# Will this change to a Trainium2 kernel pass its check?

The kernel runs 3 model parts in a row (wan, longf, mobilellm) on the 8 cores of one Trainium2 chip. It is written with Tile and Bass and kept as a source tree under src/, which a build step joins into one file. The check builds it, runs it in the instruction-level simulator with the race detector on, and compares the outputs with a reference. The source before the change passes.

## The change

~~~diff
--- a/src/schedule.py
+++ b/src/schedule.py
@@ -38,8 +38,6 @@
     consts.build(kit)
     begin(kit)
     norm.measure(kit)
-    norm.run(kit)
-    norm.rope_tables(kit)
     qkv.queries(kit)
     qkv.keys(kit)
     qkv.values(kit)
--- a/src/wan/norm.py
+++ b/src/wan/norm.py
@@ -45,51 +45,54 @@
             s.finish(dve, sb["x_half1"])
             s.finish(act, sb["ln_stat"], sb["eps6"])
             s.finish(s.pe, sb["heat"], kit.ps[1])
-def run(kit):
-    nc, sb = kit.nc, kit.sb
-    with section(kit, "wan norm turned") as s:
-        pe, dve, act = s.pe, s.dve, s.act
-        turned, emptied = {}, {}
-        def turn(b, k):
-            j = 12 * b + k
-            p = kit.bank16(j % 4)[:, 0:256]
-            if j >= 4:
-                pe.after(*emptied[j - 4])
-            for a in range(2):
-                last = nc.tensor.transpose(p[:, a * 128:(a + 1) * 128], tile(kit, 2 * b + a)[:, k * 128:(k + 1) * 128], sb["ident"][:])
-            turned[j] = pe.did(last)
-        def modulate(b, k):
-            j = 12 * b + k
-            p, out = kit.bank16(j % 4)[:, 0:256], sb[f"h_t{b}"][:, k, :]
-            scale, shift = sb["mod"][:, 12 + k:13 + k], sb["mod"][:, k:k + 1]
-            line = act if k % 5 in (0, 2) else dve
-            line.after(pe, turned[j])
-            if line is dve:
-                n = dve.did(nc.vector.tensor_scalar(out=out, in0=p, scalar1=scale, scalar2=shift, op0=ALU.mult, op1=ALU.add))
-            else:
-                n = act.did(nc.scalar.activation(out, p, ACT.Identity, scale=scale, bias=shift))
-            emptied[j] = (line, n)
-            if k >= C.KT - 4:
-                s.finish(line, sb[f"h_t{b}"])
+class Turned:
+    def __init__(self, kit, s):
+        self.kit, self.s, self.turned, self.emptied = kit, s, {}, {}
+    def begin(self):
+        kit, s = self.kit, self.s
         warm(kit, s, 4, 14)
         ready = mod.apply_first(kit, s, kit.bank(7)[:, 0:24])
-        act.after(dve, ready)
-        dve.after(dve, ready)
-        s.refill(dve, ready, "w_cq1")
-        for k in range(3):
-            turn(0, k)
-        for j in range(24):
-            modulate(j // 12, j % 12)
-            if j + 3 < 24:
-                turn((j + 3) // 12, (j + 3) % 12)
-        s.finish(pe, sb["x_half0"], sb["x_half1"], sb["ident"], sb["halves"], sb["mod_a_rows"], sb["heat"], kit.ps[2])
-        s.finish(dve, sb["mod"], sb["vecs"], kit.ps[0], kit.ps[1], kit.ps[3])
-        s.finish(act, kit.ps[1], kit.ps[0])
-def rope_tables(kit):
+        s.act.after(s.dve, ready)
+        s.dve.after(s.dve, ready)
+        s.refill(s.dve, ready, "w_cq1")
+    def psum(self, b, k):
+        return self.kit.bank16(4 * b + k % 4)[:, 0:256]
+    def turn(self, b, k):
+        kit, pe = self.kit, self.s.pe
+        if k >= 4:
+            pe.after(*self.emptied[b, k - 4])
+        for a in range(2):
+            last = kit.nc.tensor.transpose(self.psum(b, k)[:, a * 128:(a + 1) * 128], tile(kit, 2 * b + a)[:, k * 128:(k + 1) * 128], kit.sb["ident"][:])
+        self.turned[b, k] = pe.did(last)
+    def modulate(self, b, k):
+        nc, sb, line, p = self.kit.nc, self.kit.sb, self.s.act if k % 5 in (0, 2) else self.s.dve, self.psum(b, k)
+        scale, shift, out = sb["mod"][:, 12 + k:13 + k], sb["mod"][:, k:k + 1], sb[f"h_t{b}"][:, k, :]
+        line.after(self.s.pe, self.turned[b, k])
+        if line is self.s.dve:
+            n = line.did(nc.vector.tensor_scalar(out=out, in0=p, scalar1=scale, scalar2=shift, op0=ALU.mult, op1=ALU.add))
+        else:
+            n = line.did(nc.scalar.activation(out, p, ACT.Identity, scale=scale, bias=shift))
+        self.emptied[b, k] = (line, n)
+        self.s.touch(line, 4 * b + k % 4)
+    def run(self, b, ahead, step):
+        for k in range(C.KT + ahead):
+            if k < C.KT:
+                self.turn(b, k)
+                step()
+            if k >= ahead:
+                self.modulate(b, k - ahead)
+    def wait(self, b):
+        for line in (self.s.act, self.s.dve):
+            self.s.pe.after(line, max(n for (tiles, _), (by, n) in self.emptied.items() if tiles == b and by is line))
+    def finish(self):
+        s, sb = self.s, self.kit.sb
+        s.finish(s.pe, sb["x_half0"], sb["x_half1"], sb["ident"], sb["halves"], sb["mod_a_rows"], sb["heat"])
+        s.finish(s.dve, sb["mod"], sb["vecs"], sb["h_t0"], sb["h_t1"])
+        s.finish(s.act, sb["h_t0"], sb["h_t1"])
+def rope_tables(kit, s):
     nc, sb = kit.nc, kit.sb
-    with section(kit, "wan rotary tables") as s:
-        for a in range(2):
-            s.dve.did(nc.vector.tensor_copy(sb["cos2"][:, :, :, a], sb["cos"][:]))
-            s.dve.did(nc.vector.tensor_scalar(out=sb["sin2"][:, :, :, a], in0=sb["sin"][:], scalar1=-1.0 if a == 0 else 1.0, scalar2=None, op0=ALU.mult))
-        s.finish(s.dve, sb["cos"], sb["sin"], sb["cos2"], sb["sin2"])
+    for a in range(2):
+        s.dve.did(nc.vector.tensor_copy(sb["cos2"][:, :, :, a], sb["cos"][:]))
+        s.dve.did(nc.vector.tensor_scalar(out=sb["sin2"][:, :, :, a], in0=sb["sin"][:], scalar1=-1.0 if a == 0 else 1.0, scalar2=None, op0=ALU.mult))
+    s.finish(s.dve, sb["cos"], sb["sin"])
 
--- a/src/wan/qkv.py
+++ b/src/wan/qkv.py
@@ -2,14 +2,15 @@
 from src.common.exchange import gather, swap
 from src.common.lines import section
 from src.common.norms import rsqrt
-from src.wan import config as C, memkv, mod
+from src.wan import config as C, memkv, mod, norm
 from src.wan.bias import bias_row
 QUERIES, KEYS = 0, 1
-def project(kit, s, name, i, psum):
+def project(kit, s, name, i, psum, step=lambda k: None):
     w = [s.weights(f"w_{name}{j}") for j in range(2)] if i == 0 else [kit.stream.get(f"w_{name}{j}") for j in range(2)]
     if name != "v":
         bias_row(kit, psum, f"b_{name}")
     for k in range(C.KT):
+        step(k)
         h = kit.sb[f"h_t{i // 2}"][:, k, i % 2 * 128:i % 2 * 128 + 128]
         last = kit.nc.tensor.matmul(psum, lhsT=h, rhs=w[k // 6][:, k % 6, :], start=name == "v" and k == 0, stop=k == C.KT - 1)
     n = s.pe.did(last)
@@ -19,15 +20,16 @@
         if name != "v":
             s.refill(upto="w_cq1")
     return n
-def rotate(kit, s, which, i, psum, gain):
+def rotate(kit, s, which, i, psum, gain, n=None):
     nc, sb, dve, act = kit.nc, kit.sb, s.dve, s.act
     at = 4 * which + i
-    act.after(s.pe)
+    act.after(s.pe, n)
     act.after(act)
     act.did(nc.scalar.activation(sb["square"][:, 0:C.G], psum, ACT.Square, accum_out=sb["ssq"][:, at:at + 1]))
     dve.after(act)
     raw = sb["raw"][:, i % 2, :]
-    free = dve.did(nc.vector.tensor_tensor(out=raw, in0=psum, in1=sb[gain][:], op=ALU.mult))
+    dve.did(nc.vector.tensor_tensor(out=raw, in0=psum, in1=sb[gain][:], op=ALU.mult))
+    s.touch(dve, i)
     pairs = lambda x: x.rearrange("p (h f a) -> p h f a", h=3, a=2)
     cos = sb["cos2"][:, i, :, :].unsqueeze(1).to_broadcast([128, 3, 64, 2])
     dve.after(dve)
@@ -38,21 +40,40 @@
         dve.did(nc.vector.tensor_tensor(out=pairs(b)[:, :, :, x], in0=pairs(raw)[:, :, :, 1 - x], in1=sin, op=ALU.mult))
     dve.after(dve)
     dve.did(nc.vector.tensor_tensor(out=sb["rot"][:, which, i, :], in0=a, in1=b, op=ALU.add))
-    return free
 def rotated(kit, s, name, which, gain):
-    sb, free = kit.sb, {}
     for i in range(C.TILES):
-        p = kit.bank(2 * which + i % 2)[:, 0:C.G]
-        if i >= 2:
-            s.pe.after(s.dve, free[i - 2])
+        p = kit.bank(i)[:, 0:C.G]
         project(kit, s, name, i, p)
-        free[i] = rotate(kit, s, which, i, p, gain)
+        rotate(kit, s, which, i, p, gain)
+    rotated_all(kit, s, gain)
+def rotated_all(kit, s, gain):
+    sb = kit.sb
     s.finish(s.pe, sb["h_t0"], sb["h_t1"], sb["ones_sq"], sb["brow_g"])
     s.finish(s.act, sb["square"], sb["ssq"])
-    s.finish(s.dve, sb["raw"], sb["rope_a"], sb["rope_b"], sb["rot"], sb[gain], sb["cos2"], sb["sin2"], kit.ps[which])
+    s.finish(s.dve, sb["raw"], sb["rope_a"], sb["rope_b"], sb["rot"], sb[gain], sb["cos2"], sb["sin2"])
 def queries(kit):
     with section(kit, "wan queries") as s:
-        rotated(kit, s, "q", QUERIES, "g_q")
+        tiles, at, left = norm.Turned(kit, s), [kit.bank(i)[:, 0:C.G] for i in range(C.TILES)], iter(range(C.KT))
+        def turn(k):
+            if k % 2 == 0 and (j := next(left, None)) is not None:
+                tiles.turn(1, j)
+                tiles.modulate(1, j)
+        tiles.begin()
+        tiles.run(0, 3, lambda: None)
+        for _ in range(2):
+            turn(0)
+        tiles.wait(0)
+        project(kit, s, "q", 0, at[0], turn)
+        project(kit, s, "q", 1, at[1], turn)
+        norm.rope_tables(kit, s)
+        rotate(kit, s, QUERIES, 0, at[0], "g_q", s.pe.n - 1)
+        rotate(kit, s, QUERIES, 1, at[1], "g_q")
+        tiles.wait(1)
+        for i in range(2, C.TILES):
+            project(kit, s, "q", i, at[i])
+            rotate(kit, s, QUERIES, i, at[i], "g_q")
+        tiles.finish()
+        rotated_all(kit, s, "g_q")
 def keys(kit):
     nc, sb = kit.nc, kit.sb
     with gather(kit, [(sb["sum_rows"][:], sb["sum_row"][:]), mod.rows(kit, "mod_b")], "R p f -> S (R p) f"):
@@ -61,11 +82,11 @@
             rotated(kit, s, "k", KEYS, "g_k")
             memkv.keys(kit, s, kit.bank(7)[:, 0:C.G], ready)
             mod.second(kit, s, kit.bank(5)[:, 0:24], 0)
-            p = kit.bank(0)[0:9, 0:128]
+            p = kit.bank(4)[0:9, 0:128]
             s.pe.after(s.act)
             s.dve.after(s.pe, s.pe.did(nc.tensor.transpose(p, sb["ssq"][:], sb["ident_f"][:])))
             s.dve.did(nc.vector.tensor_copy(sb["sum_row"][:], p))
-            s.finish(s.dve, sb["sum_row"], kit.ps[0])
+            s.finish(s.dve, sb["sum_row"], kit.ps[2])
             mod.second(kit, s, kit.bank(5)[:, 0:24], 1)
             mod.second_out(kit, s, kit.bank(5)[:, 0:24], kit.bank(6)[0:12, 0:256])
             s.finish(s.pe, sb["ssq"], sb["ident_f"], sb["ident"])
~~~

## Review

The diff moves the body of norm.run into a class Turned in src/wan/norm.py and lets it run inside section "wan queries". It uses s.touch, s.finish, s.refill and pe.after. What does the code before and around the hunk of src/wan/norm.py hold and finish, and which helper names does it import?

~~~text
$ cat -n src/wan/norm.py | sed -n '1,60p'
1	from src.common.base import ACT, ALU, EXP_SET
2	from src.common.lines import section
3	from src.common.norms import moments, normalize, rsqrt, stats
4	from src.common.warm import warm
5	from src.wan import config as C, mod
6	from src.wan.tokens import half
7	def load(kit, s, piece, engine, pid):
8	    x = kit.sb[f"x_half{piece}"]
9	    s.load(f"load_x{piece}", x, half(x, kit.ins["wan_x"], pid % 2, 2 * piece, 2), engine)
10	def load_rope(kit, s, engine, pid):
11	    for name in ("cos", "sin"):
12	        s.load("load_d", kit.sb[name], half(kit.sb[name], kit.ins[f"wan_{name}"], pid % 2, 0, 4), engine)
13	def tile(kit, i):
14	    return kit.sb[f"x_half{i // 2}"][:, i % 2, :]
15	def measure(kit):
16	    nc, sb = kit.nc, kit.sb
17	    with mod.spread_first(kit):
18	        with section(kit, "wan modulation a, norm") as s:
19	            act, dve = s.act, s.dve
20	            st = [sb["ln_stat"][:, 21 * i:21 * i + 21] for i in range(C.TILES)]
21	            ends = {}
22	            def look(i):
23	                for c in range(3):
24	                    stats(s, tile(kit, i), st[i], c, 3)
25	                moments(s, st[i], 3)
26	                act.after(dve)
27	                rsqrt(s, st[i][:, 20:21], st[i][:, 19:20], "eps6")
28	                ends[i] = act.n
29	            def divide(i):
30	                dve.after(act, ends[i])
31	                normalize(s, tile(kit, i), tile(kit, i), st[i][:, 18:19], st[i][:, 20:21])
32	            mod.vectors(kit, s)
33	            nc.scalar.preload_act_table_set(EXP_SET)
34	            warm(kit, s, 2, 8)
35	            look(0)
36	            look(1)
37	            mod.first(kit, s)
38	            divide(0)
39	            divide(1)
40	            s.finish(dve, sb["x_half0"])
41	            look(2)
42	            look(3)
43	            divide(2)
44	            divide(3)
45	            s.finish(dve, sb["x_half1"])
46	            s.finish(act, sb["ln_stat"], sb["eps6"])
47	            s.finish(s.pe, sb["heat"], kit.ps[1])
48	def run(kit):
49	    nc, sb = kit.nc, kit.sb
50	    with section(kit, "wan norm turned") as s:
51	        pe, dve, act = s.pe, s.dve, s.act
52	        turned, emptied = {}, {}
53	        def turn(b, k):
54	            j = 12 * b + k
55	            p = kit.bank16(j % 4)[:, 0:256]
56	            if j >= 4:
57	                pe.after(*emptied[j - 4])
58	            for a in range(2):
59	                last = nc.tensor.transpose(p[:, a * 128:(a + 1) * 128], tile(kit, 2 * b + a)[:, k * 128:(k + 1) * 128], sb["ident"][:])
60	            turned[j] = pe.did(last)
~~~

src/wan/norm.py lines 1-60 import section from src.common.lines and warm, mod and rsqrt; run opens its own section, and turn waits on emptied before reusing one of banks 0-3. The lines did not show what finish or touch do. src/common/lines.py is named in the import: does s define touch, after, did, finish, refill and n, and what does each wait on or release?

~~~text
$ cat -n src/common/lines.py | sed -n '1,80p'
1	from contextlib import contextmanager
2	class Line:
3	    def __init__(self, engine, sem):
4	        self.engine, self.sem, self.n = engine, sem, 0
5	    def did(self, inst, by=1):
6	        inst.then_inc(self.sem, by)
7	        self.n += by
8	        return self.n
9	    def after(self, line, n=None):
10	        self.engine.wait_ge(line.sem, line.n if n is None else n)
11	class Section:
12	    def __init__(self, kit):
13	        nc, sem = kit.nc, kit.sems
14	        self.kit, self.done, self.loaded, self.read, self.groups, self.touched, self.recent = kit, {}, {}, {}, {}, {}, []
15	        self.pe, self.dve, self.act = Line(nc.tensor, sem["pe"]), Line(nc.vector, sem["dve"]), Line(nc.scalar, sem["act"])
16	        self.pool, self.sp = Line(nc.gpsimd, sem["pool"]), Line(nc.sync, sem["sp"])
17	    def finish(self, line, *tensors, n=None):
18	        self.done.setdefault((line.sem, line.n if n is None else n), []).extend(t[:] for t in tensors)
19	    def claim(self, line, *tensors):
20	        line.engine.clobber_nop([line.engine.lower_ap(t[:]) for t in tensors])
21	    def touch(self, line, *banks):
22	        for bank in banks:
23	            self.touched[line.sem, bank // 2] = line.n
24	    def load(self, group, tensor, parts, engine=None, reads=()):
25	        engine = engine or self.kit.nc.sync
26	        sem = self.kit.sems[group]
27	        entry = self.groups.setdefault(group, [sem, 0, []])
28	        for dst, src in parts:
29	            engine.dma_start(out=dst, in_=src).then_inc(sem, 16)
30	            entry[1] += 16
31	        entry[2] += [tensor, *reads]
32	    def weights(self, name, line=None):
33	        stream = self.kit.stream
34	        slot = stream.slot(name)
35	        if slot in self.loaded:
36	            (line or self.pe).engine.wait_ge(stream.sems[slot], self.loaded[slot])
37	        return stream.get(name)
38	    def drop(self, name, line=None, n=None, hold=False):
39	        stream, line = self.kit.stream, line or self.pe
40	        self.read[stream.slot(name)] = (line, line.n if n is None else n)
41	        stream.release(name)
42	        if not hold:
43	            self.refill()
44	    def release(self, name):
45	        self.kit.stream.release(name)
46	    def refill(self, line=None, n=None, upto=None, pace=None):
47	        stream = self.kit.stream
48	        if line:
49	            self.sp.after(line, n)
50	        while (slot := stream.free(upto)) is not None:
51	            if slot in self.read:
52	                self.sp.after(*self.read[slot])
53	            if pace and len(self.recent) >= pace:
54	                self.sp.engine.wait_ge(*self.recent[-pace])
55	            self.loaded[slot] = stream.issue(self.loaded.get(slot, 0))
56	            self.recent.append((stream.sems[slot], self.loaded[slot]))
57	    def prefetch(self, count):
58	        stream = self.kit.stream
59	        for _ in range(count):
60	            slot = stream.free(None)
61	            self.loaded[slot] = stream.issue()
62	    def keep(self, *names, line=None):
63	        stream, line = self.kit.stream, line or self.pe
64	        for name in names:
65	            self.read[stream.slot(name)] = (line, line.n)
66	    def close(self):
67	        stream = self.kit.stream
68	        for slot, (line, n) in self.read.items():
69	            if slot not in self.loaded:
70	                self.finish(line, stream.slots[slot], n=n)
71	        for (sem, pair), n in self.touched.items():
72	            self.done.setdefault((sem, n), []).append(self.kit.ps[pair][:])
73	        for line in (self.pe, self.dve, self.act, self.pool, self.sp):
74	            if line.n:
75	                self.done.setdefault((line.sem, line.n), [])
76	        for sem, n, tensors in self.groups.values():
77	            self.done.setdefault((sem, n), []).extend(t[:] for t in tensors)
78	        for slot, n in self.loaded.items():
79	            self.done.setdefault((stream.sems[slot], n), []).append(stream.slots[slot][:])
80	@contextmanager
~~~

src/common/lines.py lines 17-23 and 66-79 show that finish puts tensors into done under the line's count at the call or a given n, touch records the line's count per semaphore and PSUM pair (bank // 2), and close adds the touched pairs to done. The section manager itself starts at line 80. How does it release what done holds?

~~~text
$ cat -n src/common/lines.py | sed -n '80,140p'
80	@contextmanager
81	def section(kit, name):
82	    s = Section(kit)
83	    with kit.tc.tile_critical(name=name, done=s.done):
84	        yield s
85	        s.close()
~~~

src/common/lines.py lines 66-79 release a touched pair at the count that its last touch recorded, per semaphore. The diff changes the users in src/wan/qkv.py: project, rotate, rotated, queries and keys. What do the old lines 1-80 do with psum banks, semaphores and weights, and which readers of bank 0 to 7 lie in section queries and section keys?

~~~text
$ cat -n src/wan/qkv.py | sed -n '1,80p'
1	from src.common.base import ACT, ALU
2	from src.common.exchange import gather, swap
3	from src.common.lines import section
4	from src.common.norms import rsqrt
5	from src.wan import config as C, memkv, mod
6	from src.wan.bias import bias_row
7	QUERIES, KEYS = 0, 1
8	def project(kit, s, name, i, psum):
9	    w = [s.weights(f"w_{name}{j}") for j in range(2)] if i == 0 else [kit.stream.get(f"w_{name}{j}") for j in range(2)]
10	    if name != "v":
11	        bias_row(kit, psum, f"b_{name}")
12	    for k in range(C.KT):
13	        h = kit.sb[f"h_t{i // 2}"][:, k, i % 2 * 128:i % 2 * 128 + 128]
14	        last = kit.nc.tensor.matmul(psum, lhsT=h, rhs=w[k // 6][:, k % 6, :], start=name == "v" and k == 0, stop=k == C.KT - 1)
15	    n = s.pe.did(last)
16	    if i == C.TILES - 1:
17	        s.drop(f"w_{name}0", hold=True)
18	        s.drop(f"w_{name}1", hold=True)
19	        if name != "v":
20	            s.refill(upto="w_cq1")
21	    return n
22	def rotate(kit, s, which, i, psum, gain):
23	    nc, sb, dve, act = kit.nc, kit.sb, s.dve, s.act
24	    at = 4 * which + i
25	    act.after(s.pe)
26	    act.after(act)
27	    act.did(nc.scalar.activation(sb["square"][:, 0:C.G], psum, ACT.Square, accum_out=sb["ssq"][:, at:at + 1]))
28	    dve.after(act)
29	    raw = sb["raw"][:, i % 2, :]
30	    free = dve.did(nc.vector.tensor_tensor(out=raw, in0=psum, in1=sb[gain][:], op=ALU.mult))
31	    pairs = lambda x: x.rearrange("p (h f a) -> p h f a", h=3, a=2)
32	    cos = sb["cos2"][:, i, :, :].unsqueeze(1).to_broadcast([128, 3, 64, 2])
33	    dve.after(dve)
34	    a, b = sb["rope_a"][:, i % 2, :], sb["rope_b"][:, i % 2, :]
35	    dve.did(nc.vector.tensor_tensor(out=pairs(a), in0=pairs(raw), in1=cos, op=ALU.mult))
36	    for x in range(2):
37	        sin = sb["sin2"][:, i, :, x].unsqueeze(1).to_broadcast([128, 3, 64])
38	        dve.did(nc.vector.tensor_tensor(out=pairs(b)[:, :, :, x], in0=pairs(raw)[:, :, :, 1 - x], in1=sin, op=ALU.mult))
39	    dve.after(dve)
40	    dve.did(nc.vector.tensor_tensor(out=sb["rot"][:, which, i, :], in0=a, in1=b, op=ALU.add))
41	    return free
42	def rotated(kit, s, name, which, gain):
43	    sb, free = kit.sb, {}
44	    for i in range(C.TILES):
45	        p = kit.bank(2 * which + i % 2)[:, 0:C.G]
46	        if i >= 2:
47	            s.pe.after(s.dve, free[i - 2])
48	        project(kit, s, name, i, p)
49	        free[i] = rotate(kit, s, which, i, p, gain)
50	    s.finish(s.pe, sb["h_t0"], sb["h_t1"], sb["ones_sq"], sb["brow_g"])
51	    s.finish(s.act, sb["square"], sb["ssq"])
52	    s.finish(s.dve, sb["raw"], sb["rope_a"], sb["rope_b"], sb["rot"], sb[gain], sb["cos2"], sb["sin2"], kit.ps[which])
53	def queries(kit):
54	    with section(kit, "wan queries") as s:
55	        rotated(kit, s, "q", QUERIES, "g_q")
56	def keys(kit):
57	    nc, sb = kit.nc, kit.sb
58	    with gather(kit, [(sb["sum_rows"][:], sb["sum_row"][:]), mod.rows(kit, "mod_b")], "R p f -> S (R p) f"):
59	        with section(kit, "wan keys") as s:
60	            ready = memkv.turn_memory(kit, s)
61	            rotated(kit, s, "k", KEYS, "g_k")
62	            memkv.keys(kit, s, kit.bank(7)[:, 0:C.G], ready)
63	            mod.second(kit, s, kit.bank(5)[:, 0:24], 0)
64	            p = kit.bank(0)[0:9, 0:128]
65	            s.pe.after(s.act)
66	            s.dve.after(s.pe, s.pe.did(nc.tensor.transpose(p, sb["ssq"][:], sb["ident_f"][:])))
67	            s.dve.did(nc.vector.tensor_copy(sb["sum_row"][:], p))
68	            s.finish(s.dve, sb["sum_row"], kit.ps[0])
69	            mod.second(kit, s, kit.bank(5)[:, 0:24], 1)
70	            mod.second_out(kit, s, kit.bank(5)[:, 0:24], kit.bank(6)[0:12, 0:256])
71	            s.finish(s.pe, sb["ssq"], sb["ident_f"], sb["ident"])
72	def diagonal(kit, s, out, column):
73	    return s.dve.did(kit.nc.vector.tensor_scalar(out=out, in0=kit.sb["ident"][:], scalar1=column, scalar2=None, op0=ALU.mult))
74	def feature_major(kit, s, which, name, banks, ready, free=()):
75	    nc, sb, (pe, dve, act), out_of = kit.nc, kit.sb, (s.pe, s.dve, s.act), []
76	    for h in range(C.HEADS):
77	        p = kit.bank(banks[h])
78	        if h < len(free) and free[h]:
79	            pe.after(*free[h])
80	        for i in range(C.TILES):
~~~

src/common/lines.py lines 81-85 show tile_critical with done as the boundary. src/wan/qkv.py lines 45-52 and 61-70 show old keys on banks 2 and 3, bank 0 for the ssq transpose. Open hazards: x_half0/1 bytes now live with cos2, raw, rope_a, rot; bank 4 against memkv; ps[2] released early; slots refilled inside queries. Which lines in src/wan name these tiles?

~~~text
$ grep -rnE 'x_half|rope_[ab]\b|"raw"|"rot"|cos2|h_t[01]|"heat"|"square"|mod_a_rows|"halves"|brow_g|sum_row\b' src/wan
src/wan/norm.py:8:    x = kit.sb[f"x_half{piece}"]
src/wan/norm.py:14:    return kit.sb[f"x_half{i // 2}"][:, i % 2, :]
src/wan/norm.py:40:            s.finish(dve, sb["x_half0"])
src/wan/norm.py:45:            s.finish(dve, sb["x_half1"])
src/wan/norm.py:47:            s.finish(s.pe, sb["heat"], kit.ps[1])
src/wan/norm.py:85:        s.finish(pe, sb["x_half0"], sb["x_half1"], sb["ident"], sb["halves"], sb["mod_a_rows"], sb["heat"], kit.ps[2])
src/wan/norm.py:92:            s.dve.did(nc.vector.tensor_copy(sb["cos2"][:, :, :, a], sb["cos"][:]))
src/wan/norm.py:94:        s.finish(s.dve, sb["cos"], sb["sin"], sb["cos2"], sb["sin2"])
src/wan/bias.py:5:    s.load("load_k", sb["brow_g"], [(sb["brow_g"][row:row + 1, col:col + 384], ins[f"wan_{name}"][:].unsqueeze(0)) for name, (row, col) in GROUPED.items()])
src/wan/bias.py:20:        rhs = kit.sb["brow_g"][row:row + 1, col + lo:col + lo + n]
src/wan/query.py:16:        squared.append(act.did(nc.scalar.activation(sb["square"][:, 0:512], kit.bank(c), ACT.Square, accum_out=sb["cq"][:, c:c + 1])))
src/wan/query.py:40:    s.finish(act, sb["square"], sb["eps6"])
src/wan/cross.py:104:        s.finish(s.pe, sb["memkv_all"], sb["p2"], sb["p2_t"], sb["heat"], *(sb[f"q2_t{c}"] for c in range(3)))
src/wan/cross_output.py:49:            s.finish(pe, *(sb[f"cmix{c}"] for c in range(3)), sb["x2_h"], sb["ident"], sb["heat"])
src/wan/plan.py:7:    ("mod_a", [128, 12], F32, "w_mod", "w_mod"), ("mod_a_row", [12, 1, 128], F32, "w_mod", "w_ln"), ("mod_a_rows", [96, 1, 128], F32, "w_mod", "w_ln"),
src/wan/plan.py:14:    ("brow", [128, D], BF, "w_attn", "w_cq"), ("brow_g", [128, 768], BF, "w_mod", "w_qkv"),
src/wan/plan.py:17:    *((f"x_half{j}", [128, 2, D], BF, "w_mod", "w_ln") for j in range(2)), ("ln_stat", [128, 84], F32, "w_ln", "w_ln"), *((f"h_t{b}", [128, KT, 256], BF, "w_ln", "w_qkv") for b in range(2)),
src/wan/plan.py:19:    ("cos2", [128, TILES, 64, 2], BF, "w_ln", "w_qkv"), ("sin2", [128, TILES, 64, 2], BF, "w_ln", "w_qkv"),
src/wan/plan.py:20:    ("raw", [128, 2, G], BF, "w_qkv", "w_qkv"), ("rope_a", [128, 2, G], BF, "w_qkv", "w_qkv"), ("rope_b", [128, 2, G], BF, "w_qkv", "w_qkv"),
src/wan/plan.py:21:    ("rot", [128, 2, TILES, G], BF, "w_qkv", "w_qkv"), ("square", [128, 512], BF, "w_qkv", "w_cq"),
src/wan/plan.py:22:    ("ssq", [128, 9], F32, "w_qkv", "w_qkv"), ("sum_row", [9, 128], F32, "w_qkv", "w_qkv"), ("sum_rows", [72, 128], F32, "w_qkv", "w_qkv"),
src/wan/mod.py:32:    return s.pe.did(kit.nc.tensor.matmul(psum, lhsT=rows, rhs=kit.sb["halves"][:], start=True, stop=True))
src/wan/mod.py:61:    add_up(kit, s, sb["mod_a_rows"][:, 0, :], psum)
src/wan/mod.py:81:    s.finish(s.pe, sb["halves"], sb["mod_b_rows"])
src/wan/memkv.py:31:    n = s.act.did(nc.scalar.activation(sb["square"][:, 0:C.G], psum, ACT.Square, accum_out=sb["ssq"][:, 8:9]))
src/wan/memkv.py:32:    s.finish(s.act, sb["square"], sb["ssq"], kit.ps[3])
src/wan/qkv.py:27:    act.did(nc.scalar.activation(sb["square"][:, 0:C.G], psum, ACT.Square, accum_out=sb["ssq"][:, at:at + 1]))
src/wan/qkv.py:29:    raw = sb["raw"][:, i % 2, :]
src/wan/qkv.py:32:    cos = sb["cos2"][:, i, :, :].unsqueeze(1).to_broadcast([128, 3, 64, 2])
src/wan/qkv.py:34:    a, b = sb["rope_a"][:, i % 2, :], sb["rope_b"][:, i % 2, :]
src/wan/qkv.py:40:    dve.did(nc.vector.tensor_tensor(out=sb["rot"][:, which, i, :], in0=a, in1=b, op=ALU.add))
src/wan/qkv.py:50:    s.finish(s.pe, sb["h_t0"], sb["h_t1"], sb["ones_sq"], sb["brow_g"])
src/wan/qkv.py:51:    s.finish(s.act, sb["square"], sb["ssq"])
src/wan/qkv.py:52:    s.finish(s.dve, sb["raw"], sb["rope_a"], sb["rope_b"], sb["rot"], sb[gain], sb["cos2"], sb["sin2"], kit.ps[which])
src/wan/qkv.py:58:    with gather(kit, [(sb["sum_rows"][:], sb["sum_row"][:]), mod.rows(kit, "mod_b")], "R p f -> S (R p) f"):
src/wan/qkv.py:67:            s.dve.did(nc.vector.tensor_copy(sb["sum_row"][:], p))
src/wan/qkv.py:68:            s.finish(s.dve, sb["sum_row"], kit.ps[0])
src/wan/qkv.py:83:            last = nc.tensor.matmul(p[:, i * 128:(i + 1) * 128], lhsT=sb["rot"][:, which, i, h * 128:(h + 1) * 128], rhs=sb["diag8"][:, 4 * which + i, :], start=True, stop=True)
src/wan/qkv.py:127:            s.finish(pe, sb["h_t0"], sb["h_t1"], sb["ones_sq"], sb["brow_g"], sb["mem_t"], sb["rot"], sb["sum_rows"], sb["pick"], sb["ident"], sb["mk"], *kit.ps)
~~~

The diff drops kit.ps[2] from the finish in src/wan/norm.py and moves the ssq transpose to bank 4 beside mod.second on bank 5. Which lines in src touch a PSUM bank or the pair list kit.ps, and in which functions of mod do they lie?

~~~text
$ grep -rnE 'kit\.bank|kit\.ps\[|\.touch\(|def (warm|bank|bank16|turn_memory|keys|second|second_out|apply_first|bias_row|vectors|first)\b' src
src/wan/down.py:15:    matmuls(kit, s, 1, 1, [kit.bank(4)[:, 0:384]], [s.weights("w_down1_0")], ((0, 0, AHEAD),))
src/wan/down.py:17:    s.finish(s.pe, kit.sb["hid"], kit.ps[2])
src/wan/down.py:23:            banks = [kit.bank(4 * half + c)[:, 0:384] for c in range(2)]
src/wan/down.py:30:                s.finish(line, sb[f"part{half}"], kit.ps[2 * half])
src/wan/down.py:38:        self.banks = [kit.bank(4 * half + 2 + c)[:, 0:384] for c in range(2)]
src/wan/down.py:52:        self.s.touch(dve, 4 * self.half + 2 + c)
src/wan/norm.py:47:            s.finish(s.pe, sb["heat"], kit.ps[1])
src/wan/norm.py:55:            p = kit.bank16(j % 4)[:, 0:256]
src/wan/norm.py:63:            p, out = kit.bank16(j % 4)[:, 0:256], sb[f"h_t{b}"][:, k, :]
src/wan/norm.py:75:        ready = mod.apply_first(kit, s, kit.bank(7)[:, 0:24])
src/wan/norm.py:85:        s.finish(pe, sb["x_half0"], sb["x_half1"], sb["ident"], sb["halves"], sb["mod_a_rows"], sb["heat"], kit.ps[2])
src/wan/norm.py:86:        s.finish(dve, sb["mod"], sb["vecs"], kit.ps[0], kit.ps[1], kit.ps[3])
src/wan/norm.py:87:        s.finish(act, kit.ps[1], kit.ps[0])
src/wan/bias.py:17:def bias_row(kit, psum, name, lo=0, n=384):
src/wan/query.py:13:        ready.append(dve.did(nc.vector.tensor_tensor(out=sb["q2"][:, cut(c)], in0=kit.bank(c), in1=sb["g_cq"][:, cut(c)], op=ALU.mult)))
src/wan/query.py:16:        squared.append(act.did(nc.scalar.activation(sb["square"][:, 0:512], kit.bank(c), ACT.Square, accum_out=sb["cq"][:, c:c + 1])))
src/wan/query.py:21:        turned.append(turn(kit, s, c, sb["q2"], kit.bank16(bank)))
src/wan/query.py:24:        pe.after(dve, dve.did(nc.vector.tensor_copy(sb[f"q2_t{c}"][:], blocks(kit.bank16(bank)))))
src/wan/cross.py:24:        self.s.touch(dve, (4, 6, 0)[g])
src/wan/cross.py:36:        self.s.touch(act, (4, 6, 0)[g])
src/wan/cross.py:63:        self.s.touch(act, 2)
src/wan/cross.py:65:        self.s.touch(dve, 2)
src/wan/cross.py:68:        o = self.kit.bank((4, 6, 5)[g])
src/wan/cross.py:79:        self.s.touch(dve, (4, 6, 5)[g])
src/wan/output.py:17:            dve.did(nc.vector.tensor_tensor(out=sb["x1"][:, cut(c)], in0=kit.bank(c), in1=sb["gate2"][:, cut(c)], op=ALU.mult))
src/wan/output.py:18:            s.finish(dve, kit.ps[c // 2])
src/wan/output.py:22:            p = kit.bank16(3 + c)
src/wan/output.py:25:            s.finish(act, kit.ps[(3 + c) // 2], sb[f"x1_t{c}"])
src/wan/cross_output.py:21:                dve.did(nc.vector.tensor_tensor(out=sb["x2"][:, cut(c)], in0=kit.bank(c), in1=sb["x1"][:, cut(c)], op=ALU.add))
src/wan/cross_output.py:22:                s.finish(dve, kit.ps[c // 2])
src/wan/cross_output.py:33:                p = kit.bank16((3 + k) % 8)[:, 0:128]
src/wan/cross_output.py:46:                s.finish(line, sb[f"h2{k // 4}"], kit.ps[(3 + k) % 8 // 2])
src/wan/mod.py:33:def vectors(kit, s):
src/wan/mod.py:35:    cond, vecs = kit.bank(7)[:, 0:3], kit.bank16(6)[:, 0:93]
src/wan/mod.py:40:    s.finish(act, kit.ps[3])
src/wan/mod.py:44:    s.finish(dve, sb["vecs"], kit.ps[3])
src/wan/mod.py:47:def first(kit, s):
src/wan/mod.py:49:    cols, rows = kit.bank(5)[:, 0:12], kit.bank(4)[0:12, 0:128]
src/wan/mod.py:52:    s.finish(s.dve, sb["mod_a"], sb["mod_a_row"], kit.ps[2])
src/wan/mod.py:59:def apply_first(kit, s, psum):
(142 lines in all)
~~~

The first list put x_half0/1 and mod_a_rows in src/wan/plan.py lines 7 and 17 with last phase w_ln, and raw, rope_a, rope_b, rot, square and ssq in lines 20-22 with first phase w_qkv. The second list showed banks 4, 5, 6 and 7 in src/wan/mod.py; it stops before memkv. What do the phases of src/wan/plan.py mean, and are offsets set there for tiles now used together?

~~~text
$ cat -n src/wan/plan.py | sed -n '1,75p'
1	from src.common.base import BF, F32
2	from src.wan.config import D, G, H, HALF, HEADS, HT, KT, TILES
3	STAGES = ["w_mod", "w_ln", "w_qkv", "w_attn", "w_mix", "w_o", "w_cq", "w_cross", "w_co", "w_up", "w_down", "w_out"]
4	BUFFERS = [
5	    ("cond_row", [1, 384], BF, "w_mod", "w_mod"), ("cond", [128, 3], BF, "w_mod", "w_attn"),
6	    ("vec_rows", [93, 128], BF, "w_mod", "w_mod"), ("vecs", [128, 93], F32, "w_mod", "w_up"),
7	    ("mod_a", [128, 12], F32, "w_mod", "w_mod"), ("mod_a_row", [12, 1, 128], F32, "w_mod", "w_ln"), ("mod_a_rows", [96, 1, 128], F32, "w_mod", "w_ln"),
8	    ("mod_b", [128, 24], F32, "w_qkv", "w_qkv"), ("mod_b_row", [12, 2, 128], F32, "w_qkv", "w_attn"), ("mod_b_rows", [96, 2, 128], F32, "w_qkv", "w_attn"),
9	    ("gate_rows", [12, 2, 128], BF, "w_qkv", "w_attn"),
10	    ("mod", [128, 72], F32, "w_mod", "w_co"),
11	    ("mem", [128, D], BF, "w_mod", "w_qkv"), ("mem_t", [128, KT, 128], BF, "w_qkv", "w_qkv"),
12	    ("mk", [128, G], BF, "w_qkv", "w_qkv"), ("memkv", [128, 6, 128], BF, "w_qkv", "w_o"),
13	    ("memkv_all", [128, 8, 6, 128], BF, "w_qkv", "w_cross"),
14	    ("brow", [128, D], BF, "w_attn", "w_cq"), ("brow_g", [128, 768], BF, "w_mod", "w_qkv"),
15	    ("g_q", [128, G], BF, "w_mod", "w_qkv"), ("g_k", [128, G], BF, "w_mod", "w_qkv"), ("g_ck", [128, G], BF, "w_mod", "w_qkv"),
16	    ("g_cq", [128, D], BF, "w_attn", "w_cq"),
17	    *((f"x_half{j}", [128, 2, D], BF, "w_mod", "w_ln") for j in range(2)), ("ln_stat", [128, 84], F32, "w_ln", "w_ln"), *((f"h_t{b}", [128, KT, 256], BF, "w_ln", "w_qkv") for b in range(2)),
18	    ("cos", [128, TILES, 64], BF, "w_mod", "w_ln"), ("sin", [128, TILES, 64], BF, "w_mod", "w_ln"),
19	    ("cos2", [128, TILES, 64, 2], BF, "w_ln", "w_qkv"), ("sin2", [128, TILES, 64, 2], BF, "w_ln", "w_qkv"),
20	    ("raw", [128, 2, G], BF, "w_qkv", "w_qkv"), ("rope_a", [128, 2, G], BF, "w_qkv", "w_qkv"), ("rope_b", [128, 2, G], BF, "w_qkv", "w_qkv"),
21	    ("rot", [128, 2, TILES, G], BF, "w_qkv", "w_qkv"), ("square", [128, 512], BF, "w_qkv", "w_cq"),
22	    ("ssq", [128, 9], F32, "w_qkv", "w_qkv"), ("sum_row", [9, 128], F32, "w_qkv", "w_qkv"), ("sum_rows", [72, 128], F32, "w_qkv", "w_qkv"),
23	    ("rstd", [128, 9], F32, "w_qkv", "w_qkv"), ("stat", [128, 64], F32, "w_cross", "w_co"),
24	    ("diag8", [128, 8, 128], BF, "w_qkv", "w_qkv"), ("diag4", [128, 4, 128], BF, "w_cross", "w_cross"), ("diag_m", [128, 128], BF, "w_qkv", "w_qkv"),
25	    *((f"k_{o}{h}", [128, 512], BF, "w_qkv", "w_attn") for h in range(HEADS) for o in ("own", "oth")),
26	    ("v_own", [128, TILES, G], BF, "w_qkv", "w_attn"), ("v_oth", [128, TILES, G], BF, "w_qkv", "w_attn"),
27	    *((f"q_t{h}", [128, 512], BF, "w_qkv", "w_attn") for h in range(HEADS)),
28	    ("prob_wide", [128, 3, 1024], BF, "w_attn", "w_attn"), ("prob_t_wide", [128, 3, 1024], BF, "w_attn", "w_attn"),
29	    ("diag", [128, 3, 2, 128], BF, "w_attn", "m_attn"), ("att_stat", [128, 24], F32, "w_attn", "m_attn"),
30	    *((f"mix{h}", [128, 8, 64], BF, "w_attn", "w_mix") for h in range(3)), *((f"mix_all{h}", [128, 8, 64], BF, "w_attn", "w_o") for h in range(3)),
31	    ("x_own", [128, D], BF, "w_attn", "w_o"), ("gate2", [128, D], BF, "w_attn", "w_o"), ("gate5", [128, D], BF, "w_attn", "l_o"),
32	    ("x1", [128, D], F32, "w_o", "w_up"), ("b_co", [128, D], BF, "w_attn", "w_o"), ("b_down", [128, D], BF, "w_up", "w_up"), ("x1_b", [128, D], BF, "w_o", "w_o"), *((f"x1_t{c}", [128, 4, 128], BF, "w_o", "w_cq") for c in range(3)),
33	    ("q2", [128, D], BF, "w_cq", "w_cq"), *((f"q2_t{c}", [128, 4, 128], BF, "w_cq", "w_cross") for c in range(3)), ("cq", [128, 4], F32, "w_cq", "w_cross"),
34	    ("p2", [128, H, 256], BF, "w_cross", "w_cross"), ("p2_t", [128, 2 * H, 128], BF, "w_cross", "w_cross"),
35	    *((f"cmix{c}", [128, 4, 128], BF, "w_cross", "w_co") for c in range(3)), ("x2", [128, D], F32, "w_co", "l_o"),
36	    ("x2_h", [128, D], BF, "w_co", "w_co"), *((f"h2{o}{c}", [128, 4, 128], BF, "w_co", "w_up") for c in range(3) for o in ("", "_oth")),
37	    ("hid", [128, HT, 256], BF, "w_up", "l_o"), ("x2g", [128, 384], F32, "w_down", "l_o"),
38	    *((f"part{i}{o}", [128, HALF], BF, "w_down", "l_o") for i in range(2) for o in ("", "_oth")),
39	    *((f"y0_{h}", [128, HALF], BF, "w_down", "l_down") for h in ("lo", "hi")),
40	]
~~~

The bank list showed src/wan/mod.py lines 35-59 on banks 4 to 7, and the diff calls mod.apply_first, mod.second and mod.second_out. Which engine reads or writes bank 7 in apply_first and bank 5 and bank 6 later, and on what counts are pairs 2 and 3 released?

~~~text
$ cat -n src/wan/mod.py | sed -n '14,90p'
14	    views = [s.weights(n) for n in names]
15	    for b in blocks:
16	        for k in range(3):
17	            w = views[k // per][:, k % per, b * 128:b * 128 + 128]
18	            last = kit.nc.tensor.matmul(psum[:, b:b + 1], lhsT=w, rhs=kit.sb["cond"][:, k:k + 1], start=k == 0, stop=k == 2)
19	    s.pe.did(last)
20	    for n in names if last_of_all else ():
21	        s.drop(n, hold=True)
22	def rows_out(kit, s, cols, psum, rows, psum_out):
23	    nc, parts = kit.nc, rows.shape[1]
24	    s.dve.after(s.pe)
25	    s.dve.did(nc.vector.tensor_copy(cols, psum))
26	    s.pe.after(s.dve)
27	    for i in range(parts):
28	        last = nc.tensor.transpose(psum_out[:, 128 * i:128 * i + 128], cols[:, 12 * i:12 * i + 12], kit.sb["ident_f"][:])
29	    s.dve.after(s.pe, s.pe.did(last))
30	    s.dve.did(nc.vector.tensor_copy(rows, psum_out.rearrange("p (a f) -> p a f", a=parts)))
31	def add_up(kit, s, rows, psum):
32	    return s.pe.did(kit.nc.tensor.matmul(psum, lhsT=rows, rhs=kit.sb["halves"][:], start=True, stop=True))
33	def vectors(kit, s):
34	    nc, sb, (pe, dve, act) = kit.nc, kit.sb, (s.pe, s.dve, s.act)
35	    cond, vecs = kit.bank(7)[:, 0:3], kit.bank16(6)[:, 0:93]
36	    for k in range(3):
37	        last = nc.tensor.matmul(cond[:, k:k + 1], lhsT=sb["cond_row"][0:1, k * 128:k * 128 + 128], rhs=sb["ones_sq"][0:1, 0:1], start=True, stop=True)
38	    act.after(pe, pe.did(last))
39	    act.did(nc.scalar.activation(sb["cond"][:], cond, ACT.Silu))
40	    s.finish(act, kit.ps[3])
41	    pe.did(nc.tensor.transpose(vecs, sb["vec_rows"][:, :], sb["ident"][0:93, 0:93]))
42	    dve.after(pe)
43	    dve.did(nc.vector.tensor_copy(sb["vecs"][:], vecs))
44	    s.finish(dve, sb["vecs"], kit.ps[3])
45	    pe.after(act)
46	    s.finish(pe, sb["cond_row"], sb["vec_rows"], sb["ident"], sb["ones_sq"])
47	def first(kit, s):
48	    sb = kit.sb
49	    cols, rows = kit.bank(5)[:, 0:12], kit.bank(4)[0:12, 0:128]
50	    partial(kit, s, ["w_mod_a0", "w_mod_a1"], 2, range(12), cols)
51	    rows_out(kit, s, sb["mod_a"][:], cols, sb["mod_a_row"][:], rows)
52	    s.finish(s.dve, sb["mod_a"], sb["mod_a_row"], kit.ps[2])
53	    s.finish(s.pe, sb["cond"], sb["ident_f"])
54	def rows(kit, name):
55	    flat = lambda x: x[:].rearrange("p a f -> p (a f)")
56	    return flat(kit.sb[f"{name}_rows"]), flat(kit.sb[f"{name}_row"])
57	def spread_first(kit):
58	    return gather(kit, [rows(kit, "mod_a")], "R p f -> S (R p) f")
59	def apply_first(kit, s, psum):
60	    nc, sb = kit.nc, kit.sb
61	    add_up(kit, s, sb["mod_a_rows"][:, 0, :], psum)
62	    s.dve.after(s.pe)
63	    s.dve.did(nc.vector.tensor_tensor(out=sb["mod"][:, 0:24], in0=psum, in1=sb["vecs"][:, 0:24], op=ALU.add))
64	    s.dve.after(s.dve)
65	    return s.dve.did(nc.vector.tensor_scalar(out=sb["mod"][:, 12:24], in0=sb["mod"][:, 12:24], scalar1=1.0, scalar2=None, op0=ALU.add))
66	def second(kit, s, cols, half):
67	    partial(kit, s, ["w_mod_b0", "w_mod_b1", "w_mod_b2"], 1, range(12 * half, 12 * half + 12), cols, half == 1)
68	def second_out(kit, s, cols, psum):
69	    sb = kit.sb
70	    rows_out(kit, s, sb["mod_b"][:], cols, sb["mod_b_row"][:], psum)
71	    s.finish(s.dve, sb["mod_b"], sb["mod_b_row"], kit.ps[2], kit.ps[3])
72	    s.finish(s.pe, sb["cond"], sb["ident_f"])
73	def sums(kit, s):
74	    nc, sb, psum = kit.nc, kit.sb, kit.bank(6)[:, 0:48]
75	    for i in range(2):
76	        add_up(kit, s, sb["mod_b_rows"][:, i, :], psum[:, 24 * i:24 * i + 24])
77	    s.dve.after(s.pe)
78	    order = lambda x, names: x.rearrange(f"p ({names} b) -> p t i b", t=2, i=2)
79	    n = s.dve.did(nc.vector.tensor_tensor(
80	        out=order(sb["mod"][:, 24:72], "t i"), in0=order(psum, "i t"), in1=order(sb["vecs"][:, 24:72], "t i"), op=ALU.add))
81	    s.finish(s.pe, sb["halves"], sb["mod_b_rows"])
82	    return n
83	def gates(kit, s):
84	    for a, at in enumerate((24, 60)):
85	        last = kit.nc.tensor.transpose(kit.bank(7)[0:12, 128 * a:128 * a + 128], kit.sb["mod"][:, at:at + 12], kit.sb["ident_f"][:])
86	    return s.pe.did(last)
87	def empty_gates(kit, s, ready):
88	    nc, sb, dve = kit.nc, kit.sb, s.dve
89	    dve.after(s.pe, ready)
90	    dve.did(nc.vector.tensor_copy(sb["gate_rows"][:], kit.bank(7)[0:12, 0:256].rearrange("p (a f) -> p a f", a=2)))
~~~

src/wan/qkv.py lines 60-62 call memkv.turn_memory and memkv.keys around rotated, whose banks become 0 to 3, and the diff puts the ssq transpose in bank 4. src/wan/memkv.py line 32 finishes kit.ps[3]. Which banks does turn_memory use, and which engine empties them at which count?

~~~text
$ cat -n src/wan/memkv.py | sed -n '1,50p'
1	from src.common.base import ACT, ALU
2	from src.common.exchange import gather
3	from src.wan import config as C
4	from src.wan.bias import bias_row
5	def project(kit, s, name, psum):
6	    bias_row(kit, psum, f"b_{name}")
7	    for i in range(2):
8	        w = s.weights(f"w_{name}{i}")
9	        for k in range(6):
10	            last = kit.nc.tensor.matmul(psum, lhsT=kit.sb["mem_t"][:, 6 * i + k, :], rhs=w[:, k, :], start=False, stop=i == 1 and k == 5)
11	        s.pe.did(last)
12	        s.drop(f"w_{name}{i}", hold=True)
13	def turn_memory(kit, s):
14	    nc, sb = kit.nc, kit.sb
15	    for q in range(3):
16	        p = kit.bank16(4 + q)
17	        for j in range(4):
18	            k = 4 * q + j
19	            last = nc.tensor.transpose(p[:, j * 128:(j + 1) * 128], sb["mem"][:, k * 128:(k + 1) * 128], sb["ident"][:])
20	        s.act.after(s.pe, s.pe.did(last))
21	        n = s.act.did(nc.scalar.activation(sb["mem_t"][:, 4 * q:4 * q + 4, :], p[:, 0:512].rearrange("p (a b) -> p a b", a=4), ACT.Copy))
22	    s.finish(s.pe, sb["mem"])
23	    s.finish(s.act, kit.ps[2], sb["mem_t"])
24	    return n
25	def keys(kit, s, psum, ready):
26	    nc, sb = kit.nc, kit.sb
27	    s.pe.after(s.act, ready)
28	    project(kit, s, "ck", psum)
29	    s.act.after(s.pe)
30	    s.act.after(s.act)
31	    n = s.act.did(nc.scalar.activation(sb["square"][:, 0:C.G], psum, ACT.Square, accum_out=sb["ssq"][:, 8:9]))
32	    s.finish(s.act, sb["square"], sb["ssq"], kit.ps[3])
33	    s.dve.after(s.act, n)
34	    s.dve.did(nc.vector.tensor_tensor(out=sb["mk"][:], in0=psum, in1=sb["g_ck"][:], op=ALU.mult))
35	    s.finish(s.dve, sb["mk"], sb["g_ck"], kit.ps[3])
36	def values(kit, s, psum):
37	    project(kit, s, "cv", psum)
38	    s.act.after(s.pe)
39	    return s.act.did(kit.nc.scalar.activation(kit.sb["memkv"][:, 3:6, :], psum.rearrange("p (a b) -> p a b", a=3), ACT.Copy))
40	def turn(kit, s, psum, diag):
41	    nc, sb = kit.nc, kit.sb
42	    for h in range(3):
43	        last = nc.tensor.matmul(psum[:, h * 128:(h + 1) * 128], lhsT=sb["mk"][:, h * 128:(h + 1) * 128], rhs=diag, start=True, stop=True)
44	    s.pe.did(last)
45	    s.act.after(s.pe)
46	    return s.act.did(nc.scalar.activation(sb["memkv"][:, 0:3, :], psum.rearrange("p (a b) -> p a b", a=3), ACT.Copy))
47	def share(kit):
48	    flat = lambda x, dims: x[:].rearrange(f"{dims} a f -> {dims} (a f)")
49	    return gather(kit, [(flat(kit.sb["memkv_all"], "p r"), flat(kit.sb["memkv"], "p"))], "R p f -> S p R f")
~~~

src/wan/plan.py gives stages but no offsets; src/wan/mod.py lines 59-72 and src/wan/memkv.py lines 13-35 show bank 4 emptied by act under ready, bank 7 by dve, and ps[2] finished again in second_out. Open: x_half against raw, square, rot and ssq. Which lines turn BUFFERS and STAGES into addresses, and where is heat made and used?

~~~text
$ grep -rnE 'BUFFERS|STAGES|heat|def (bank|bank16|place|tile|alloc|stage|warm)\b|tile_critical|tile_from|offset ?=|\.tile\(|OFFSETS' src
src/wan/norm.py:13:def tile(kit, i):
src/wan/norm.py:47:            s.finish(s.pe, sb["heat"], kit.ps[1])
src/wan/norm.py:85:        s.finish(pe, sb["x_half0"], sb["x_half1"], sb["ident"], sb["halves"], sb["mod_a_rows"], sb["heat"], kit.ps[2])
src/wan/cross.py:104:        s.finish(s.pe, sb["memkv_all"], sb["p2"], sb["p2_t"], sb["heat"], *(sb[f"q2_t{c}"] for c in range(3)))
src/wan/cross_output.py:49:            s.finish(pe, *(sb[f"cmix{c}"] for c in range(3)), sb["x2_h"], sb["ident"], sb["heat"])
src/wan/plan.py:3:STAGES = ["w_mod", "w_ln", "w_qkv", "w_attn", "w_mix", "w_o", "w_cq", "w_cross", "w_co", "w_up", "w_down", "w_out"]
src/wan/plan.py:4:BUFFERS = [
src/wan/qkv.py:99:            def tile(i):
src/mobilellm/output.py:51:            s.finish(pe, sb["m_mix_a_all"], sb["m_mix_b_all"], sb["m_yo"], sb["m_x1"], sb["m_sq"], sb["m_xg"], sb["ident"], sb["ident_f"], sb["ones_sq"], sb["heat"], *kit.ps)
src/mobilellm/plan.py:3:STAGES = ["m_in", "m_qkv", "m_attn", "m_o", "m_up", "m_down", "m_out"]
src/mobilellm/plan.py:4:BUFFERS = [
src/schedule.py:16:FIRST, LAST = w_plan.STAGES[0], m_plan.STAGES[-1]
src/schedule.py:97:        rows = [(*r, FIRST, LAST) for r in consts.ROWS] + w_plan.BUFFERS + l_plan.BUFFERS + m_plan.BUFFERS
src/schedule.py:98:        kit.sb = Arena(ctx, nc, rows, landing.GROUPS, w_plan.STAGES + l_plan.STAGES + m_plan.STAGES)
src/common/warm.py:1:def warm(kit, s, bank, count):
src/common/warm.py:3:        kit.nc.tensor.matmul(kit.bank(bank), lhsT=kit.sb["ident"][:], rhs=kit.sb["heat"][:], start=True, stop=True)
src/common/base.py:21:    def bank(self, b):
src/common/base.py:25:    def bank16(self, b):
src/common/arena.py:14:def place(rows, stages, base, far):
src/common/arena.py:43:            nc.alloc_sbuf_tensor_at(f"ring{i}", [128, SLOT_BYTES // 2], BF, offset=base + i * SLOT_BYTES)
src/common/arena.py:51:                self.of[name] = nc.alloc_sbuf_tensor_at(name, list(shape), dtype, offset=base + at)
src/common/arena.py:55:            self.of[name] = nc.alloc_sbuf_tensor_at(name, list(shape), dtype, offset=base + at + offset)
src/common/lines.py:83:    with kit.tc.tile_critical(name=name, done=s.done):
src/common/consts.py:6:    ("eps6", [128, 1], F32), ("eps5", [128, 1], F32), ("pick", [72, 9], F32), ("halves", [96, 24], F32), ("heat", [128, 512], BF), ("lower", [128, 128], BF), ("upper", [128, 128], BF),
src/common/consts.py:28:        fills = (("heat", 0.5), ("ident", 1.0), ("ident_f", 1.0), ("lower", 0.0), ("upper", 0.0), ("ones_sq", 1.0), ("eps6", 1e-6), ("eps5", 1e-5))
src/common/consts.py:37:        for name in ("ones_sq", "heat", "eps6", "eps5"):
src/common/attend.py:17:    def __init__(self, kit, s, units, tag, out_bank, heat=(), refill=(None, None), banks=(0, 1, 2), step=None):
src/common/attend.py:22:        self.kit, self.s, self.units, self.wide, self.out_bank, self.heat = kit, s, units, wide, out_bank, heat
src/common/attend.py:142:            if n < len(self.heat):
src/common/attend.py:143:                warm(self.kit, self.s, *self.heat[n])
src/common/attend.py:162:        s.finish(s.pe, self.probs, kit.sb["ident"], self.turns, *[kit.sb["heat"]] * bool(self.heat), *read)
src/longf/plan.py:3:STAGES = ["l_in", "l_qkv", "l_attn", "l_o", "l_up", "l_down", "l_out"]
src/longf/plan.py:4:BUFFERS = [
src/build.py:181:    def place(name):
~~~

The list points to src/common/arena.py lines 14-55 for addresses, to src/schedule.py lines 97-98 for the stages, and to src/common/warm.py line 3 where heat is read by a matmul. heat comes from src/common/consts.py line 6. How does place reuse bytes when one row ends at w_ln and another begins at w_qkv, and does a stage end free x_half before raw begins?

~~~text
$ cat -n src/common/arena.py | sed -n '1,64p'
1	from src.common.base import BF, F32, U8, nbytes
2	ARENA_BYTES = 206 * 1024
3	RING_SLOTS, SLOT_BYTES = 20, 6144
4	PAD = 64
5	FAR = 5
6	def round_up(n):
7	    return (n + PAD - 1) // PAD * PAD
8	def plan(rows, stages, base):
9	    for far in range(FAR, 0, -1):
10	        out = place(rows, stages, base, far)
11	        if not isinstance(out, str):
12	            return out
13	    raise AssertionError(out)
14	def place(rows, stages, base, far):
15	    at = {s: i for i, s in enumerate(stages)}
16	    size_of = lambda r: round_up(nbytes(r[1], r[2]))
17	    life = lambda r: at[r[4]] - at[r[3]] + 1
18	    todo = sorted(rows, key=lambda r: (life(r) < len(stages), -life(r) * size_of(r), r[0]))
19	    placed, out = [], {}
20	    for name, shape, dtype, first, last in todo:
21	        lo, hi, size = at[first], at[last], round_up(nbytes(shape, dtype))
22	        assert lo <= hi and name not in out, name
23	        best = None
24	        for offset in sorted({0, *(o + s for o, s, _, _ in placed), *(o - size for o, _, _, _ in placed)}):
25	            if offset < 0 or offset + size > base:
26	                continue
27	            gap = far
28	            for o, s, a, b in placed:
29	                if o < offset + size and offset < o + s:
30	                    gap = min(gap, a - hi if a > hi else lo - b)
31	            if gap > 0 and (best is None or gap > best[0]):
32	                best = (gap, offset)
33	        if not best:
34	            return f"{name}: no {size} bytes at {first}..{last}"
35	        placed.append((best[1], size, lo, hi))
36	        out[name] = (best[1], shape, dtype)
37	    return out
38	class Arena:
39	    def __init__(self, ctx, nc, rows, groups, stages):
40	        region = ctx.enter_context(nc.sbuf_tensor("arena", [128, ARENA_BYTES], U8))
41	        base = nc.lookup_mloc(region).addr
42	        self.ring = [
43	            nc.alloc_sbuf_tensor_at(f"ring{i}", [128, SLOT_BYTES // 2], BF, offset=base + i * SLOT_BYTES)
44	            for i in range(RING_SLOTS)
45	        ]
46	        at, self.of, named = RING_SLOTS * SLOT_BYTES, {}, {r[0]: r for r in rows}
47	        for group in groups:
48	            size = 0
49	            for name in group:
50	                _, shape, dtype, _, _ = named.pop(name)
51	                self.of[name] = nc.alloc_sbuf_tensor_at(name, list(shape), dtype, offset=base + at)
52	                size = max(size, round_up(nbytes(shape, dtype)))
53	            at += size
54	        for name, (offset, shape, dtype) in plan(list(named.values()), stages, ARENA_BYTES - at).items():
55	            self.of[name] = nc.alloc_sbuf_tensor_at(name, list(shape), dtype, offset=base + at + offset)
56	        self.ps = [ctx.enter_context(nc.psum_tensor(f"ps{i}", [128, 1024], F32)) for i in range(4)]
57	    def __getitem__(self, name):
58	        return self.of[name]
~~~

src/common/arena.py lines 27-34 accept a gap of one stage, so w_qkv rows may share bytes with w_ln rows; the groups at lines 47-53 lie apart from each other and from the planned rows, while the rows of one group start at the same offset. The diff keeps heat in finish. act's square write waits for pe and for act's own count, with no direct wait on dve, while dve reads cos and sin. Does a GROUPS list in src hold cos, sin, x_half, square or ssq?

~~~text
$ grep -rnE 'GROUPS|"cos"|"sin"|x_half[01]|"square", \[|"ssq", \[|"mod_a_rows"|"sum_rows"|"brow_g"|"k_oth' src
src/landing.py:1:GROUPS = (
src/landing.py:3:    ("k_oth0", "l_mix_all"), ("k_oth1",), ("k_oth2",),
src/landing.py:5:    ("mod_a_rows",), ("sum_rows",), ("mod_b_rows", "m_r_all"),
src/wan/norm.py:11:    for name in ("cos", "sin"):
src/wan/norm.py:40:            s.finish(dve, sb["x_half0"])
src/wan/norm.py:45:            s.finish(dve, sb["x_half1"])
src/wan/norm.py:85:        s.finish(pe, sb["x_half0"], sb["x_half1"], sb["ident"], sb["halves"], sb["mod_a_rows"], sb["heat"], kit.ps[2])
src/wan/norm.py:92:            s.dve.did(nc.vector.tensor_copy(sb["cos2"][:, :, :, a], sb["cos"][:]))
src/wan/norm.py:93:            s.dve.did(nc.vector.tensor_scalar(out=sb["sin2"][:, :, :, a], in0=sb["sin"][:], scalar1=-1.0 if a == 0 else 1.0, scalar2=None, op0=ALU.mult))
src/wan/norm.py:94:        s.finish(s.dve, sb["cos"], sb["sin"], sb["cos2"], sb["sin2"])
src/wan/bias.py:5:    s.load("load_k", sb["brow_g"], [(sb["brow_g"][row:row + 1, col:col + 384], ins[f"wan_{name}"][:].unsqueeze(0)) for name, (row, col) in GROUPED.items()])
src/wan/bias.py:20:        rhs = kit.sb["brow_g"][row:row + 1, col + lo:col + lo + n]
src/wan/plan.py:7:    ("mod_a", [128, 12], F32, "w_mod", "w_mod"), ("mod_a_row", [12, 1, 128], F32, "w_mod", "w_ln"), ("mod_a_rows", [96, 1, 128], F32, "w_mod", "w_ln"),
src/wan/plan.py:14:    ("brow", [128, D], BF, "w_attn", "w_cq"), ("brow_g", [128, 768], BF, "w_mod", "w_qkv"),
src/wan/plan.py:18:    ("cos", [128, TILES, 64], BF, "w_mod", "w_ln"), ("sin", [128, TILES, 64], BF, "w_mod", "w_ln"),
src/wan/plan.py:21:    ("rot", [128, 2, TILES, G], BF, "w_qkv", "w_qkv"), ("square", [128, 512], BF, "w_qkv", "w_cq"),
src/wan/plan.py:22:    ("ssq", [128, 9], F32, "w_qkv", "w_qkv"), ("sum_row", [9, 128], F32, "w_qkv", "w_qkv"), ("sum_rows", [72, 128], F32, "w_qkv", "w_qkv"),
src/wan/mod.py:61:    add_up(kit, s, sb["mod_a_rows"][:, 0, :], psum)
src/wan/attention.py:19:        q=sb[f"q_t{h}"][:, i * 128:(i + 1) * 128], keys=[sb[f"k_own{h}"][:], sb[f"k_oth{h}"][:]],
src/wan/attention.py:43:            pipe.finish(*(sb[f"{name}{h}"] for name in ("q_t", "k_own", "k_oth") for h in range(C.HEADS)), sb["v_own"], sb["v_oth"])
src/wan/qkv.py:50:    s.finish(s.pe, sb["h_t0"], sb["h_t1"], sb["ones_sq"], sb["brow_g"])
src/wan/qkv.py:58:    with gather(kit, [(sb["sum_rows"][:], sb["sum_row"][:]), mod.rows(kit, "mod_b")], "R p f -> S (R p) f"):
src/wan/qkv.py:94:    with swap(kit, [*((sb[f"k_oth{h}"][:], sb[f"k_own{h}"][:]) for h in range(C.HEADS)), (sb["v_oth"][:], sb["v_own"][:])]):
src/wan/qkv.py:109:            act.after(pe, pe.did(nc.tensor.matmul(psum, lhsT=sb["sum_rows"][:], rhs=sb["pick"][:], start=True, stop=True)))
src/wan/qkv.py:127:            s.finish(pe, sb["h_t0"], sb["h_t1"], sb["ones_sq"], sb["brow_g"], sb["mem_t"], sb["rot"], sb["sum_rows"], sb["pick"], sb["ident"], sb["mk"], *kit.ps)
src/mobilellm/config.py:2:GROUPS, BLOCKS, WIDE, HALF = 6, 5, 640, 1536
src/mobilellm/enter.py:7:    for name in ("cos", "sin"):
src/mobilellm/attend.py:43:    with deliver(kit, [sb["m_mix_a_all"][:], sb["m_mix_b_all"][:]], lambda me: sends(kit, me), C.GROUPS):
src/schedule.py:17:GROUPS_OF_LOADS = ("load_a", "load_c0", "load_x0", "load_x1", "load_b", "load_c", "load_d", "load_e", "load_f", "load_g", "load_h", "load_i", "load_j", "load_k")
src/schedule.py:98:        kit.sb = Arena(ctx, nc, rows, landing.GROUPS, w_plan.STAGES + l_plan.STAGES + m_plan.STAGES)
src/schedule.py:100:        kit.sems = {name: tc.alloc_semaphore(name) for name in ("pe", "dve", "act", "pool", "sp", *GROUPS_OF_LOADS)}
src/common/base.py:8:GROUPS = [list(range(CORES))]
src/common/exchange.py:5:from src.common.base import CORES, GROUPS, POOL, SP
src/common/exchange.py:13:    with kit.tc.collective(replica_groups=GROUPS, shared_outs=[*outs, *wholes], sems=sems, stream=f"chip{kit.turn % STREAMS}") as cc:
src/common/exchange.py:30:    with kit.tc.collective(replica_groups=GROUPS, shared_outs=outs, sems=len(pairs), alternate_barrier_sems=True, stream="pair") as cc:
src/common/exchange.py:51:    with kit.tc.collective(replica_groups=GROUPS, shared_outs=outs, sems=len(outs), alternate_barrier_sems=True, stream="deliver") as cc:
src/common/exchange.py:72:    with kit.tc.collective(replica_groups=GROUPS, shared_outs=wholes, sems=len(wholes), alternate_barrier_sems=True, stream=f"rank0-{kit.collected}") as cc:
src/common/exchange.py:78:    with kit.tc.collective(replica_groups=GROUPS, shared_outs=outs + wholes, sems=len(pairs) + len(wholes), alternate_barrier_sems=True, stream="pair") as cc:
src/longf/config.py:1:T, D, HID, OWN, MAIN, TILES, KT, GROUPS = 640, 768, 3072, 80, 64, 5, 6, 6
src/longf/output.py:27:        for k in range(C.GROUPS):
(43 lines in all)
~~~

That list shows mod_a_rows and sum_rows in src/landing.py, but it stopped at 40 of 43 lines and printed no GROUPS entry for cos, sin, x_half, square or ssq. The bytes shared by square or ssq with cos or sin stay open; the waits on banks and on x_half close on lines read. Does the check of the changed kernel pass?

## Verdict

1. The change moves the transposes, modulation and rotary tables into section "wan queries" and gives each projected tile its own bank, 0 to 3. Before, section ends and free[i-2] guarded these accesses.
2. h_t and banks 0-3: tiles.wait(0) holds pe for the last act and dve modulate counts of half 0, wait(1) for those of half 1. The 12 turns of half 1 are 2 before project 0, 6 in it and 4 in project 1, so all are issued before wait(1).
3. Bank 7: dve reads it in apply_first (mod.py 59-65). The turn into bank 7 follows wait(0), whose modulates follow ready.
4. x_half against w_qkv rows (plan.py 17-22, arena.py 27-34): rotate 0 makes act wait for pe.n - 1, the last turn of half 1, and dve waits for act. The same count covers project 0.
5. Keys: turn_memory reads bank 4 on act (memkv.py 16-21); the ssq transpose follows pe.after(act). mod.second uses bank 5, and second_out finishes ps[2] again (mod.py 71). Pairs 0 and 1 are released through touch (lines.py 71-72).
6. Ring: refill waits for ready and for recorded reads (lines.py 46-56).
7. Open: act writes square and ssq without waiting for the dve reads of cos and sin. It matters where the planner overlaps them; their offsets were not read. It prefers larger gaps, so an overlap is likely absent. This risk weighs most; a pass is likely.

Forecast: passes.

## The check

~~~text
tile_stack_wan_longf_mobilellm.py: 49 modules, 2576 lines
Relative error of output 0 in the simulator: 2.555e-03
Relative error of output 1 in the simulator: 5.157e-03
Relative error of output 2 in the simulator: 6.198e-03
1 passed
~~~

## What the pass rests on

The changed kernel passed, with relative errors of 2.555e-03, 5.157e-03 and 6.198e-03. The diff issues projections 2 and 3 after tiles.wait(1), and the waits in Turned.turn reach only emptied slice k - 4. Is tiles.wait(1) what orders the last writes of h_t1 before the matmuls?

In queries, tiles.wait(1) makes pe wait for the last act and dve modulations of half 1 before projection 2 reads h_t1. Without it, the latest waits come from Turned.turn: slice 10 waits for slice 6 on dve and slice 11 for slice 7 on act. By the rule k % 5 in (0, 2), slices 8, 9 and 11 are written by dve and slice 10 by act, with nothing ordering them before the pe matmuls. The race detector should report a data race on h_t1 between a matmul and a modulation.

~~~diff
--- a/src/wan/qkv.py
+++ b/src/wan/qkv.py
@@ -68,7 +68,6 @@
         norm.rope_tables(kit, s)
         rotate(kit, s, QUERIES, 0, at[0], "g_q", s.pe.n - 1)
         rotate(kit, s, QUERIES, 1, at[1], "g_q")
-        tiles.wait(1)
         for i in range(2, C.TILES):
             project(kit, s, "q", i, at[i])
             rotate(kit, s, QUERIES, i, at[i], "g_q")
~~~

The build likely succeeds and the run likely stops with RaceCondition on h_t1, a pe matmul reading a slice from 8 to 11 against its dve or act write in Turned.modulate.

~~~text
tile_stack_wan_longf_mobilellm.py: 49 modules, 2575 lines
E   concourse.bass_interp.WorkerRaceCondition: Worker process crashed during simulation: 1 (exit code 1), 2 (exit code 1), 3 (exit code 1), 4 (exit code 1), 5 (exit code 1), 6 (exit code 1), 7 (exit code 1), 8 (exit code 1)
E   Worker 1 raised bass_rust.RaceCondition: Single-core race (core 0)
E   READ(timed_kernel/h_t1_163) without proper synchronization with prior op WRITE(timed_kernel/h_t1_163) which is DVE instruction #45, but this READ is only synchronized with DVE instructions through #44.
E   Prior Instruction I-681 : DVE TensorScalarPtr wait:S[pe]>=27 out=[dt.bfloat16@timed_kernel/h_t1_163_set+2048:[[3072, 128], [1, 256]]] in=[dt.bfloat16@ps2_set:[[2048, 128], [1, 256]], dt.float32@timed_kernel/mod_222_set+20:[[72, 128], [1, 1]], dt.float32@timed_kernel/mod_222_set+8:[[72, 128], [1, 1]]] op0=AluOpType.mult reverse0=False op1=AluOpType.add reverse1=False apply_transpose=False is_tensor_scalar_addr=False is_scalar_tensor_tensor=False is_tensor_tensor_scan=False negate_second_output=False  update:S[dve]++1 layer=timed_kernel
E   Current Instruction I-744 :  PE Matmult out=[dt.float32@ps1_set:[[1024, 128], [1, 384]]] in=[dt.bfloat16@timed_kernel/ring3_97_set+768:[[3072, 128], [1, 384]], dt.bfloat16@timed_kernel/h_t1_163_set+2048:[[3072, 128], [1, 128]]] start_tensor_calc=False stop_tensor_calc=False tile_size=(128, 128) tile_position=(0, 0)  layer=timed_kernel
E   Prior WRITE AP: PhysicalAccessPattern(ap=[[3072, 128], [1, 256]], offset=2048, dtype=dt.bfloat16, dynamic_ap_info=None, memref='timed_kernel/h_t1_163', memsetref='timed_kernel/h_t1_163_set', shape_register=None, bass_ap=None)
E   Current READ AP: PhysicalAccessPattern(ap=[[3072, 128], [1, 128]], offset=2048, dtype=dt.bfloat16, dynamic_ap_info=None, memref='timed_kernel/h_t1_163', memsetref='timed_kernel/h_t1_163_set', shape_register=None, bass_ap=None)
E   Shadow view of prior WRITE:338
E   Shadow view of current READ:385
E   Prior Instruction Traceback:
E     File "test_sim_stack_wan_longf_mobilellm.py", line 1161, in test_tile_stack_wan_longf_mobilellm
E       _rtest()
E     File "test_sim_stack_wan_longf_mobilellm.py", line 867, in test_tile_stack_wan_longf_mobilellm
E       _ret = tile_stack_wan_longf_mobilellm_kernel(tc, ins, outs)
E     File "src/main.py:7, in tile_stack_wan_longf_mobilellm_kernel
E       schedule__run(tc, ins, outs)
E     File "src/schedule.py:103, in schedule__run
E       schedule__wan_layer(kit, y0)
E     File "src/schedule.py:41, in schedule__wan_layer
E       wan_qkv__queries(kit)
E     File "src/wan/qkv.py:67, in wan_qkv__queries
E       wan_qkv__project(kit, s, "q", 1, at[1], turn)
E     File "src/wan/qkv.py:13, in wan_qkv__project
E       step(k)
E     File "src/wan/qkv.py:60, in turn
E       tiles.modulate(1, j)
E     File "src/wan/norm.py:72, in modulate
E       n = line.did(nc.vector.tensor_scalar(out=out, in0=p, scalar1=scale, scalar2=shift, op0=common_base__ALU.mult, op1=common_base__ALU.add))
E   Current Instruction Traceback:
E     File "test_sim_stack_wan_longf_mobilellm.py", line 1161, in test_tile_stack_wan_longf_mobilellm
E       _rtest()
E     File "test_sim_stack_wan_longf_mobilellm.py", line 867, in test_tile_stack_wan_longf_mobilellm
E       _ret = tile_stack_wan_longf_mobilellm_kernel(tc, ins, outs)
E     File "src/main.py:7, in tile_stack_wan_longf_mobilellm_kernel
E       schedule__run(tc, ins, outs)
E     File "src/schedule.py:103, in schedule__run
E       schedule__wan_layer(kit, y0)
E     File "src/schedule.py:41, in schedule__wan_layer
E       wan_qkv__queries(kit)
E     File "src/wan/qkv.py:72, in wan_qkv__queries
...
E     File "src/wan/qkv.py:15, in wan_qkv__project
E       last = kit.nc.tensor.matmul(psum, lhsT=h, rhs=w[k // 6][:, k % 6, :], start=name == "v" and k == 0, stop=k == wan_config__KT - 1)
E   caused by RuntimeError: in instruction I-744: OpDebugInfo(OpDebugInfoData { op_name: None, tensorizer_id: None, filename: Some("tile_stack_wan_longf_mobilellm.py"), lineno: Some(2301), bass_funcname: Some("wan_qkv__project"), kernel_name: Some("test_tile_stack_wan_longf_mobilellm:timed_kernel"), 
E   (The other workers' errors are in this exception's `raised`, and on stderr.)
1 failed
~~~

## Why

In src/wan/qkv.py, queries calls tiles.wait(1) before projections 2 and 3, so pe waits for the highest recorded act and dve counts among the half 1 modulations, which write h_t1. Without that line the run failed with RaceCondition: a pe matmul read slice 8 of h_t1 (offset 2048), synchronized with DVE instructions through #44, while #45 had written that slice. The runs do not isolate tiles.wait(0), rotate's pe.n - 1 wait or the bank changes in keys. For h_t1, the check passed with the modulations in the earlier section "wan norm turned", and with them inside "wan queries" under tiles.wait(1); it failed inside "wan queries" when pe's waits on half 1 modulations were those of Turned.turn on slice k - 4 alone.

Read before the verdict: src/wan/norm.py:1-60, src/common/lines.py:1-80, src/common/lines.py:80-140, src/wan/qkv.py:1-80, src/wan/plan.py:1-75, src/wan/mod.py:14-90, src/wan/memkv.py:1-50, src/common/arena.py:1-64.
